# Will this change to a Trainium2 kernel pass its check?

The kernel runs 3 model parts in a row (switch, bloom560, glmedge) on the 8 cores of one Trainium2 chip. It is written with Tile and Bass and kept as a source tree under src/, which a build step joins into one file. The check builds it, runs it in the instruction-level simulator with the race detector on, and compares the outputs with a reference. The source before the change passes.

## The change

~~~diff
--- a/src/bloom560/attention.py
+++ b/src/bloom560/attention.py
@@ -4,6 +4,7 @@
     order = [(0, range(0, 4)), (1, range(0, 4)), (0, range(4, 8)), (1, range(7, 3, -1))]
     units = [(h, i, 128 * i + 128) for h, tiles in order for i in tiles]
     on_dve = (1, 3, 5, 7, 9, 13)
+    fill = range(10, 16)
     def __init__(self, k, projections):
         super().__init__(k)
         a, self.projections = k.a, projections
--- a/src/common/exchange.py
+++ b/src/common/exchange.py
@@ -66,7 +66,8 @@
         pieces = lambda rows: rows.rearrange("r j f -> r (j f)").rearrange("r (c e) -> c r e", e=2048)
         sync = self.k.nc.sync
         if len(self.parts) > 1:
-            sync.dma_start(out=rows[:, 1:, :, :], in_=every[:, 1:, :, :])
+            out, in_ = (x.rearrange("b r j f -> (r j) b f") for x in (rows[:, 1:, :, :], every[:, 1:, :, :]))
+            sync.dma_start(out=out, in_=in_)
             return
         for b in range(4):
             sync.dma_start(out=pieces(rows[b, 1:, :, :]), in_=pieces(every[b, 1:, :, :]))
--- a/src/common/softmax.py
+++ b/src/common/softmax.py
@@ -14,6 +14,7 @@
 class Units:
     key = values = s = p = pt = nat = negm = rec = back = None
     units = on_dve = ()
+    fill = ()
     def __init__(self, k):
         self.k, self.t, self.last = k, {}, len(self.units) - 1
     def wait(self, engine, *key):
@@ -32,6 +33,8 @@
         if u >= 2:
             self.wait(nc.tensor, "max", u - 2)
         out = k.a.bank(2 * (u % 2), 2)
+        if u in self.fill:
+            warm(k, 2 * (u % 2), 1)
         for x in range(0, n, 512):
             last = nc.tensor.matmul(out[:, x : min(n, x + 512)], self.q(head, tile), self.key[:, x : min(n, x + 512)], start=True, stop=True)
         self.t["score", u] = k.pe, k.pe(last)
--- a/src/switch/route.py
+++ b/src/switch/route.py
@@ -39,6 +39,7 @@
     dve(v.tensor_copy(a.nrow[:, 1:2], ps[:, 17:18]))
 def gated(k):
     a, v = k.a, k.nc.vector
+    k.dve.wait(v, k.dve.n)
     for h in range(2):
         sel, selg = (x[:, h, :].rearrange("p (c j) -> p c j", c=8) for x in (a.sel, a.selg))
         last = v.tensor_tensor(selg, sel, a.gown[:].unsqueeze(2).broadcast_to([128, 8, 16]), op=ALU.mult)
--- a/src/switch/sections.py
+++ b/src/switch/sections.py
@@ -96,19 +96,20 @@
         masked = route.masks(k)
         outproj.begin(k)
         touch(k, pe="wo1", act="sent", dve="h1", bank=6, spare=5)
+        counted = route.count(k, masked)
         outproj.project_own(k, 0)
-        counted = route.count(k, masked)
+        route.sender(k, counted)
         outproj.project_own(k, 1)
-        route.sender(k, counted)
+        route.gated(k)
+        ready = route.receiver(k)
         outproj.select(k, outproj.project_shared(k))
         finished(k, k.act, "sent")
         finished(k, k.dve, "sent")
-        warm(k, 6, 4)
+        warm(k, 6, 2)
         rows = columns.turn_rest(k, a.bank(7)[:, 420:])
+        route.turn(k, ready)
+        columns.copy_rest(k, a.bank(7)[:, 420:], rows)
         warm(k, 6, 6)
-        route.gated(k)
-        route.turn(k, route.receiver(k))
-        columns.copy_rest(k, a.bank(7)[:, 420:], rows)
 def expert(k):
     nc, a = k.nc, k.a
     with section(
@@ -119,7 +120,6 @@
         pool="hid1 alibi2",
     ):
         touch(k, pe="compact", act="hc relu1", dve="hid1", spare=5)
-        warm(k, 6, 2)
         tail = k.pool(nc.gpsimd.memset(a.hid1[:, :, experts.SLOTS :], 0.0))
         rest(k, "sent")
         got_down = load.load_expert(k, "down")
@@ -131,5 +131,5 @@
         for _ in aside:
             pass
         experts.expand(k, hid, experts.down(k, hid, tail, got_down))
-        warm(k, 2, 8)
+        warm(k, 2, 4)
 
~~~

## Review

The diff moves route.count, route.sender, route.gated, route.receiver, route.turn and columns.copy_rest inside one section of src/switch/sections.py. What order of calls, touches and finished marks stands around that hunk before the change?

~~~text
$ cat -n src/switch/sections.py | sed -n '60,136p'
60	        for i in range(4, 8):
61	            x.square(i)
62	        x.rstd(2)
63	        x.rstd(3)
64	        for i in range(4, 8):
65	            x.scale(i)
66	            if i % 2:
67	                x.turn(i // 2)
68	        k.dve.wait(nc.gpsimd, k.dve.n)
69	        ones = k.pool(nc.gpsimd.memset(a.v1[:, :, :, 64:65], 1.0))
70	        late = constants.build(k)
71	        k.pool.wait(nc.gpsimd, k.pool(nc.gpsimd.memset(a.got1a[:], 0.0)))
72	        k.pool.wait(nc.gpsimd, k.pool(nc.gpsimd.memset(a.wo1[64:128, 4:8, :], 0.0)))
73	        prepare.zero(k)
74	        keys = [qkv.keys(k, 0, first_k, on_act=True)]
75	        queries = qkv.queries(k, 0, first_q, on_act=True)
76	        for b in range(3):
77	            x.out(1, b)
78	        second_k = qkv.project(k, qkv.K, 1, x)
79	        k.pool.wait(nc.vector, first)
80	        own = qkv.own(k, 0, queries)
81	        keys.append(qkv.keys(k, 1, second_k, on_act=True))
82	        for ticket in got_b:
83	            nc.vector.wait_ge(*ticket)
84	        k.pool.wait(nc.tensor, got_w[qkv.V])
85	        attention.Attention(k, x, ones, {0: [*keys, (k.dve, own)]}, late).run()
86	def dispatch(k):
87	    a = k.a
88	    with section(
89	        k, "switch_dispatch",
90	        pe="ps ident selg compact xo got1a got1b wo1 sel h1 zeros below mown owner mine ones split blocks nrowb six eight sloperow",
91	        act="ps zeros junk_s rr h1",
92	        dve="ps gown mown rank sel pos16 selg gall mall sums mine owner split nrow nrowb cnt row16 val compact count comb expand h1 rr colv ba2 bx2",
93	    ):
94	        rest(k, "mix1b")
95	        bloom_load.load_qkv(k)
96	        masked = route.masks(k)
97	        outproj.begin(k)
98	        touch(k, pe="wo1", act="sent", dve="h1", bank=6, spare=5)
99	        outproj.project_own(k, 0)
100	        counted = route.count(k, masked)
101	        outproj.project_own(k, 1)
102	        route.sender(k, counted)
103	        outproj.select(k, outproj.project_shared(k))
104	        finished(k, k.act, "sent")
105	        finished(k, k.dve, "sent")
106	        warm(k, 6, 4)
107	        rows = columns.turn_rest(k, a.bank(7)[:, 420:])
108	        warm(k, 6, 6)
109	        route.gated(k)
110	        route.turn(k, route.receiver(k))
111	        columns.copy_rest(k, a.bank(7)[:, 420:], rows)
112	def expert(k):
113	    nc, a = k.nc, k.a
114	    with section(
115	        k, "switch_experts",
116	        pe="ps sent_in compact hc w_e_gate w_e_up hid1 w_e_down expand eo zeros",
117	        act="ps zeros colv hc relu1 eo back wraw2 wqkv2",
118	        dve="ps colv cnt ncmax flag hc relu1 hid1 eo back alibi2 wqkv2 wext2",
119	        pool="hid1 alibi2",
120	    ):
121	        touch(k, pe="compact", act="hc relu1", dve="hid1", spare=5)
122	        warm(k, 6, 2)
123	        tail = k.pool(nc.gpsimd.memset(a.hid1[:, :, experts.SLOTS :], 0.0))
124	        rest(k, "sent")
125	        got_down = load.load_expert(k, "down")
126	        bloom_load.load_out_projection(k)
127	        bloom_load.load_up(k, (0, 1))
128	        ready = experts.compaction(k)
129	        aside = chain(prepare.alongside(k), route.overflow(k))
130	        hid = experts.gate_up(k, ready, aside)
131	        for _ in aside:
132	            pass
133	        experts.expand(k, hid, experts.down(k, hid, tail, got_down))
134	        warm(k, 2, 8)
~~~

The hunk runs masks, begin, touch, project_own(0), count, project_own(1), sender, select(project_shared), finished twice, warm, turn_rest, warm, gated, turn(receiver), copy_rest; the change moves count and sender one projection earlier each, and gated and receiver before select. From the route calls in that hunk: which banks, tickets and waits do the functions of src/switch/route.py use?

~~~text
$ cat -n src/switch/route.py | sed -n '1,80p'
1	import concourse.bass as bass
2	from src.common.arena import BF
3	from src.common.kernel import ALU, AX, src
4	from src.switch.config import SLOTS, WINDOW
5	def load_gates(k):
6	    g, st, a = k.ins["switch_gates"], k.stream, k.a
7	    st.load(a.gall, a.gall[:], g[:, :].rearrange("(p i) c -> p i c", i=8))
8	    st.load(a.gown, a.gown[:], src(g, k.pid_sp * 256, (2048, 4), (8, 32), (1, 8)))
9	def masks(k):
10	    a, v, dve = k.a, k.nc.vector, k.dve
11	    v.tensor_scalar(a.mown[:], a.gown[:], 0.0, None, op0=ALU.not_equal)
12	    dve.wait(v, dve(v.tensor_scalar(a.mall[:], a.gall[:], 0.0, None, op0=ALU.not_equal)))
13	    dve.wait(v, dve(v.tensor_reduce(a.sums[:], a.mall[:].rearrange("p i c -> p c i"), axis=AX.X, op=ALU.add)))
14	    v.tensor_copy(a.mine[:, 0:1], a.sums[:, bass.ds(k.pid, 1)])
15	    return dve(v.tensor_tensor(a.split[:], a.owner[:, :, 0:8], a.sums[:].unsqueeze(1).broadcast_to([128, 8, 8]), op=ALU.mult))
16	def count(k, masked):
17	    nc, a, ps = k.nc, k.a, k.a.bank(7)
18	    k.dve.wait(nc.tensor, masked)
19	    nc.tensor.matmul(ps[:, 0:8], a.below[:], a.mown[:], start=True, stop=True)
20	    nc.tensor.matmul(ps[:, 16:17], a.owner[:].rearrange("p d j -> p (d j)"), a.mine[:, 0:1], start=True, stop=True)
21	    return k.pe(nc.tensor.matmul(ps[0:1, 64:128], a.ones[:, 0:1], a.split[:].rearrange("p r c -> p (r c)"), start=True, stop=True))
22	def sender(k, counted):
23	    nc, a, v, dve, pe, ps = k.nc, k.a, k.nc.vector, k.dve, k.pe, k.a.bank(7)
24	    pe.wait(v, counted)
25	    dve(v.tensor_copy(a.nrowb[:, 0:1], ps[:, 16:17]))
26	    v.tensor_copy(a.nrow[:, 0:1], ps[:, 16:17])
27	    v.tensor_copy(a.cnt[0:1, :], ps[0:1, 64:128])
28	    ranks = dve(v.scalar_tensor_tensor(a.rank[:], ps[:, 0:8], 1.0, a.mown[:], op0=ALU.add, op1=ALU.mult))
29	    dve.wait(nc.tensor, ranks)
30	    before = pe(nc.tensor.matmul(ps[:, 17:18], a.blocks[:], a.nrowb[:, 0:1], start=True, stop=True))
31	    dve.wait(v, ranks)
32	    dve.wait(v, dve(v.tensor_scalar(a.rank[:], a.rank[:], -1.0, None, op0=ALU.add)))
33	    wide = lambda x: x.unsqueeze(2).broadcast_to([128, 8, 16])
34	    for h in range(2):
35	        sel, pos = a.sel[:, h, :].rearrange("p (c j) -> p c j", c=8), a.pos16[:, h, :].unsqueeze(1).broadcast_to([128, 8, 16])
36	        last = v.tensor_tensor(sel, wide(a.rank[:]), pos, op=ALU.is_equal)
37	    dve(last)
38	    pe.wait(v, before)
39	    dve(v.tensor_copy(a.nrow[:, 1:2], ps[:, 17:18]))
40	def gated(k):
41	    a, v = k.a, k.nc.vector
42	    for h in range(2):
43	        sel, selg = (x[:, h, :].rearrange("p (c j) -> p c j", c=8) for x in (a.sel, a.selg))
44	        last = v.tensor_tensor(selg, sel, a.gown[:].unsqueeze(2).broadcast_to([128, 8, 16]), op=ALU.mult)
45	    return k.dve(last)
46	def receiver(k):
47	    a, v, dve = k.a, k.nc.vector, k.dve
48	    dve.wait(v, dve.n)
49	    v.tensor_scalar(a.val[:, 0, :], a.row16[:], a.nrow[:, 0:1], None, op0=ALU.is_lt)
50	    dve.wait(v, dve(v.tensor_scalar(a.val[:, 1, :], a.row16[:], a.nrow[:, 1:2], 1.0, op0=ALU.add, op1=ALU.add)))
51	    dve.wait(v, dve(v.tensor_tensor(a.val[:, 0, :], a.val[:, 0, :], a.val[:, 1, :], op=ALU.mult)))
52	    dve.wait(v, dve(v.tensor_scalar(a.val[:, 0, :], a.val[:, 0, :], -1.0, None, op0=ALU.add)))
53	    v.tensor_scalar(a.compact[:, 0, :], a.count[:], a.val[:, 0, 0:1], None, op0=ALU.is_equal)
54	    return dve(v.tensor_scalar(a.compact[:, 1, :], a.count[:], a.val[:, 0, 1:2], None, op0=ALU.is_equal))
55	def overflow(k):
56	    a, v, dve = k.a, k.nc.vector, k.dve
57	    one = lambda i: a.ncmax[0:1, i : i + 1]
58	    dve.wait(v, dve.n)
59	    v.tensor_reduce(one(9), a.cnt[0:1, :], axis=AX.X, op=ALU.max)
60	    dve.wait(v, dve(v.tensor_reduce(a.ncmax[0:1, 0:8], a.cnt[0:1, :].rearrange("p (r c) -> p c r", c=8), axis=AX.X, op=ALU.add)))
61	    dve.wait(v, dve(v.tensor_reduce(one(8), a.ncmax[0:1, 0:8], axis=AX.X, op=ALU.max)))
62	    dve.wait(v, dve(v.tensor_scalar(one(8), one(8), float(SLOTS), None, op0=ALU.is_gt)))
63	    dve.wait(v, dve(v.tensor_scalar(one(9), one(9), float(WINDOW), None, op0=ALU.is_gt)))
64	    dve.wait(v, dve(v.tensor_tensor(one(10), one(8), one(9), op=ALU.max)))
65	    dve(v.tensor_copy(a.flag[0:1, 0:1], one(10)))
66	    yield
67	def turn(k, ready):
68	    nc, a, v = k.nc, k.a, k.nc.vector
69	    bank = a.bank(7, dtype=BF)
70	    k.dve.wait(nc.tensor, ready)
71	    for h in range(2):
72	        nc.tensor.transpose(bank[:, 128 * h : 128 * h + 128], a.selg[:, h, :], a.ident[:])
73	        for s in range(2):
74	            last = nc.tensor.transpose(bank[:, 256 + 256 * s + 128 * h : 384 + 256 * s + 128 * h], a.compact[:, h, 128 * s : 128 * s + 128], a.ident[:])
75	    k.pe.wait(v, k.pe(last))
76	    v.tensor_copy(a.comb[:].rearrange("p h t -> p (h t)"), bank[:, 0:256])
77	    k.dve(v.tensor_copy(a.expand[:].rearrange("p s h t -> p (s h t)"), bank[:, 256:768]))
~~~

The lines answer: count and sender work in bank 7, columns 0:8, 16:18 and 64:128; gated now waits dve.n; receiver ends by writing compact; turn overwrites bank 7 up to bf16 column 768. From the hunk's outproj calls in src/switch/sections.py: which banks, ticket waits and tiles do begin, project_own, project_shared and select use, and does any rely on sender or gated coming at the old place?

~~~text
$ cat -n src/switch/outproj.py | sed -n '1,75p'
1	from src.common.arena import BF
2	from src.common.kernel import ACTF, ALU
3	from src.common.norm import mean_square
4	from src.common.warm import warm
5	from src.switch.config import D, EPS
6	WIDE = ((0, 512), (512, 768))
7	def begin(k):
8	    for lo, hi in WIDE:
9	        k.nc.tensor.matmul(k.a.ps[:, lo:hi], k.a.ident[:], k.a.xo[:, lo:hi], start=True, stop=False)
10	def project_own(k, i):
11	    lo, hi = WIDE[i]
12	    for r in range(8):
13	        k.nc.tensor.matmul(k.a.ps[:, lo:hi], k.a.got1a[:, r, :], k.a.wo1[:, r, lo:hi], start=False, stop=r == 7)
14	def project_shared(k):
15	    nc, a = k.nc, k.a
16	    ticks = []
17	    for lo, hi in WIDE:
18	        for r in range(8):
19	            rows = slice(64 * (r % 2), 64 * (r % 2) + 64)
20	            last = nc.tensor.matmul(a.ps[rows, lo:hi], a.got1b[64:128, r, :], a.wo1[64:128, r // 2, lo:hi], start=False, stop=r >= 6, skip_group_check=True)
21	        ticks.append(k.pe(last))
22	    return ticks
23	def select(k, ticks):
24	    nc, a, pe, act, dve = k.nc, k.a, k.pe, k.act, k.dve
25	    v, s = nc.vector, nc.scalar
26	    for i, (lo, hi) in enumerate(WIDE):
27	        pe.wait(s, ticks[i])
28	        squared = act(mean_square(nc, s, a.junk_s[:, lo:hi], a.ps[:, lo:hi], D, a.rr[:, i : i + 1]))
29	        if i == 0:
30	            act.wait(v, squared)
31	            first = dve(v.tensor_scalar(a.rr[:, 0:1], a.rr[:, 0:1], EPS, None, op0=ALU.add))
32	    act.wait(s, squared)
33	    dve.wait(s, first)
34	    act.wait(s, act(s.activation(a.rr[:, 1:2], a.rr[:, 1:2], ACTF.Ln, bias=a.rr[:, 0:1])))
35	    rstd = act(s.activation(a.rr[:, 0:1], a.rr[:, 1:2], ACTF.Exp, scale=-0.5))
36	    warm(k, 6, 4)
37	    act.wait(v, rstd)
38	    act.wait(s, rstd)
39	    wide = dve(v.tensor_scalar_mul(a.h1[:, 0:512], a.ps[:, 0:512], a.rr[:, 0:1]))
40	    act.wait(nc.tensor, act(s.activation(a.h1[:, 512:D], a.ps[:, 512:D], ACTF.Copy, scale=a.rr[:, 0:1])))
41	    for lo, hi in WIDE[::-1]:
42	        if lo == 0:
43	            dve.wait(nc.tensor, wide)
44	        for h, eng, c, copy in ((1, v, dve, v.tensor_copy), (0, s, act, s.copy)):
45	            rows = a.ps[:, 1024 * (h + 1) + lo : 1024 * (h + 1) + hi]
46	            pe.wait(eng, pe(nc.tensor.matmul(rows, a.sel[:, h, :], a.h1[:, lo:hi], start=True, stop=True)))
47	            c(copy(a.sent[:, h, lo:hi], rows))
~~~

The lines answer: begin, the two projections and select use banks 0 to 5, select's warm at line 36 writes bank 6, select reads a.sel at line 46 behind rstd and h1, and no line there needs gated late. Hazards now open: compact or selg sharing live bytes earlier, bank 7 reuse, fill in attention banks, and the rearrange in src/common/exchange.py. From that hunk: what shapes and strides do rows and every have, and who waits on the DMA?

~~~text
$ cat -n src/common/exchange.py | sed -n '1,80p'
1	from concourse import mybir
2	from concourse.replica_groups import get_cc_xor_peer_info
3	from src.common.arena import BF
4	from src.common.kernel import CORES
5	def exchange(k, parts, early=(), then=None, moves=(), **pattern):
6	    n, sent = len(parts), k.nc.gpsimd.remote_dma_broadcast_local_sem_inc * len(parts)
7	    outs = [out for out, _ in parts] + [every for _, every, _ in (*early, *moves)]
8	    with k.tc.collective(replica_groups=CORES, shared_outs=outs, sems=len(outs) + 1) as cc:
9	        local, sems = cc.sems[0], cc.sems[1:]
10	        if early:
11	            send_to_rank0(k, cc, early, sems[n:])
12	        for (out, in_), sem in zip(parts, sems):
13	            inc = cc.remote_dma_broadcast_einops(out, in_, remote_sem=sem, local_sem=local, **pattern)
14	            cc.wait_inc(sem, inc, acquire=[out])
15	        cc.wait_inc(local, sent, acquire_for_writing=[in_ for _, in_ in parts], block_collective=True)
16	        if then:
17	            then()
18	            send_to_rank0(k, cc, moves, sems[n + len(early) :])
19	def swap(k, first, moves, between, second):
20	    outs = [out for out, _ in first + second] + [every for _, every, _ in moves]
21	    with k.tc.collective(replica_groups=CORES, shared_outs=outs, sems=len(outs), stream="swap") as cc:
22	        n = len(first) + len(moves)
23	        swap_now(k, cc, first, cc.sems, moves)
24	        between()
25	        swap_now(k, cc, second, cc.sems[n:])
26	def swap_now(k, cc, pairs, sems, moves=()):
27	    for arm in k.tc.SwitchCoreId([mybir.EngineType.Pool], n=128):
28	        peer, back = (get_cc_xor_peer_info(x, 1, node_id_4=arm.node_id_4) for x in (arm.logical, arm.logical ^ 1))
29	        for (out, in_), sem in zip(pairs, sems):
30	            cc.remote_dma(out, in_, remote_sem=sem, pid=peer.peer_pid, routing_id=peer.peer_routing_id, dma_engine_mask=peer.peer_dma_mask)
31	        for (out, _), sem in zip(pairs, sems):
32	            cc.wait_inc(sem, back.peer_dma_mask.bit_count(), acquire=[out])
33	        move(cc, arm, moves, sems[len(pairs) :])
34	def on_rank0(k, work, *engines):
35	    for arm in k.tc.SwitchCoreId([mybir.EngineType.SP, *engines], n=128):
36	        if arm.logical % 8 == 0:
37	            work()
38	def send_to_rank0(k, cc, moves, sems):
39	    for arm in k.tc.SwitchCoreId([mybir.EngineType.Pool], n=128):
40	        move(cc, arm, moves, sems)
41	def move(cc, arm, moves, sems):
42	    rank = arm.logical % 8
43	    if rank:
44	        peer = get_cc_xor_peer_info(arm.logical, rank, node_id_4=arm.node_id_4)
45	        for (part, _, place), sem in zip(moves, sems):
46	            cc.remote_dma(place(rank), part, remote_sem=sem, pid=peer.peer_pid, routing_id=peer.peer_routing_id, dma_engine_mask=peer.peer_dma_mask)
47	    else:
48	        masks = [get_cc_xor_peer_info(arm.logical ^ r, r, node_id_4=arm.node_id_4).peer_dma_mask for r in range(1, 8)]
49	        for (_, every, _), sem in zip(moves, sems):
50	            cc.wait_inc(sem, sum(mask.bit_count() for mask in masks), acquire=[every])
51	class Rows:
52	    def __init__(self, k, tiles, out):
53	        rows, at, self.k, self.parts = out[:, :].rearrange("(b r j) f -> b r j f", b=4, r=8), 0, k, []
54	        for tile in tiles:
55	            n = tile.shape[1]
56	            self.parts.append((tile, k.nc.dram_tensor(f"{tile.name}_all", [4, 8, 32, n], BF), rows[:, :, :, at : at + n]))
57	            at += n
58	    def own(self):
59	        for tile, _, rows in self.parts:
60	            self.k.nc.sync.dma_start(out=rows[:, 0, :, :], in_=tile[:])
61	    def moves(self, i=0):
62	        tile, every, _ = self.parts[i]
63	        return [(tile[:], every[:, :, :, :], lambda rank: every[:, rank, :, :])]
64	    def store(self, i=0):
65	        _, every, rows = self.parts[i]
66	        pieces = lambda rows: rows.rearrange("r j f -> r (j f)").rearrange("r (c e) -> c r e", e=2048)
67	        sync = self.k.nc.sync
68	        if len(self.parts) > 1:
69	            sync.dma_start(out=rows[:, 1:, :, :], in_=every[:, 1:, :, :])
70	            return
71	        for b in range(4):
72	            sync.dma_start(out=pieces(rows[b, 1:, :, :]), in_=pieces(every[b, 1:, :, :]))
73	class Blocks:
74	    def __init__(self, k, tiles, out):
75	        self.k, self.tiles, self.out = k, tiles, out
76	    def own(self):
77	        for tile, _, cols in self.tiles:
78	            self.k.nc.scalar.dma_start(out=self.out[0:16, cols], in_=tile[0:16, :])
79	    def moves(self):
80	        place = lambda every: lambda rank: every[16 * rank : 16 * rank + 16, :]
~~~

From the diff hunk in src/common/softmax.py: before the new warm at a unit's scores, which waits free the bank pair 2 * (u % 2), who reads the scores of unit u - 2, and do those readers finish before warm writes?

~~~text
$ cat -n src/common/softmax.py | sed -n '1,80p'
1	from src.common.arena import BF
2	from src.common.kernel import ACTF, ALU
3	from src.common.warm import warm
4	COLUMNS = (slice(0, 65), slice(65, 130))
5	def spread(half, i, n, turned):
6	    if n == 4:
7	        return [(half.rearrange("p s (b j) -> p b s j", b=2), turned.rearrange("p (b s j) -> p b s j", b=2, s=8))]
8	    pairs, at = [], 0
9	    while n:
10	        m, b, s = 2 - i % 2 if n > 1 else 1, i // 2, 4 * (i % 2)
11	        pairs.append((half[:, s : s + 4 * m, 32 * b : 32 * b + 32], turned[:, at : at + 128 * m].rearrange("p (s j) -> p s j", j=32)))
12	        i, n, at = i + m, n - m, at + 128 * m
13	    return pairs
14	class Units:
15	    key = values = s = p = pt = nat = negm = rec = back = None
16	    units = on_dve = ()
17	    def __init__(self, k):
18	        self.k, self.t, self.last = k, {}, len(self.units) - 1
19	    def wait(self, engine, *key):
20	        counter, tick = self.t[key]
21	        counter.wait(engine, tick)
22	    def place(self, u):
23	        return self.units[u][1] % 4
24	    def mixed(self, u):
25	        return (6 + u // 4 % 2 if u < self.last else 7 - u // 4 % 2), self.place(u)
26	    def halves(self, u):
27	        n = self.units[u][2] // 128
28	        mid = (n + 1) // 2 if u == self.last else n
29	        return [(i, lo, hi, bank) for i, lo, hi, bank in ((0, 0, mid, 4 + u % 2), (1, mid, n, 0)) if lo < hi]
30	    def score(self, u):
31	        k, nc, (head, tile, n) = self.k, self.k.nc, self.units[u]
32	        if u >= 2:
33	            self.wait(nc.tensor, "max", u - 2)
34	        out = k.a.bank(2 * (u % 2), 2)
35	        for x in range(0, n, 512):
36	            last = nc.tensor.matmul(out[:, x : min(n, x + 512)], self.q(head, tile), self.key[:, x : min(n, x + 512)], start=True, stop=True)
37	        self.t["score", u] = k.pe, k.pe(last)
38	    def maximum(self, u):
39	        k, v, (head, tile, n) = self.k, self.k.nc.vector, self.units[u]
40	        self.wait(v, "score", u)
41	        if u >= 2:
42	            self.wait(v, "exp", u - 2, 0)
43	        self.t["max", u] = k.dve, k.dve(v.tensor_tensor_reduce(
44	            out=self.s[:, u % 2, 0:n], in0=k.a.bank(2 * (u % 2), 2)[:, 0:n], in1=self.bias(head, tile, n), scale=-1.0, scalar=3.0e38,
45	            op0=ALU.add, op1=ALU.min, accum_out=self.negm[:, u : u + 1],
46	        ))
47	    def exp(self, u):
48	        k, s = self.k, self.k.nc.scalar
49	        self.wait(s, "max", u)
50	        if u >= 2:
51	            self.wait(s, "turn", u - 2, 0)
52	        for i, lo, hi, _ in self.halves(u):
53	            x = slice(128 * lo, 128 * hi)
54	            self.t["exp", u, i] = k.act, k.act(s.activation(self.p[:, u % 2, x], self.s[:, u % 2, x], ACTF.Exp, bias=self.negm[:, u : u + 1], scale=-1.0))
55	    def turn(self, u, only=slice(None)):
56	        k, nc = self.k, self.k.nc
57	        for i, lo, hi, bank in self.halves(u)[only]:
58	            self.wait(nc.tensor, "exp", u, i)
59	            if u >= 2:
60	                self.wait(nc.tensor, *(("max", u - 1) if i else ("copy", u - 2, 0)))
61	            for j in range(lo, hi):
62	                last = nc.tensor.transpose(k.a.bank(bank, dtype=BF)[:, 128 * (j - lo) : 128 * (j - lo) + 128], self.weights(self.p[:, u % 2, :], j), k.a.ident[:])
63	            self.t["turn", u, i] = k.pe, k.pe(last)
64	    def copy(self, u):
65	        k, nc = self.k, self.k.nc
66	        on_dve = u in self.on_dve or u == self.last
67	        eng, c, copy = (nc.vector, k.dve, nc.vector.tensor_copy) if on_dve else (nc.scalar, k.act, nc.scalar.copy)
68	        for i, lo, hi, bank in self.halves(u):
69	            self.wait(eng, "turn", u, i)
70	            if u >= 2 and not i:
71	                self.wait(eng, "mix", u - 2)
72	            self.t["copy", u, i] = c, c(copy(self.pt[:, u % 2, 128 * lo : 128 * hi], k.a.bank(bank, dtype=BF)[:, 0 : 128 * (hi - lo)]))
73	    def mix(self, u):
74	        k, nc, (bank, place), taken = self.k, self.k.nc, self.mixed(u), COLUMNS[self.units[u][0]]
75	        if u % 4 == 0 and u >= 8:
76	            self.wait(nc.tensor, "sent", u - 8)
77	        if u == self.last:
78	            self.wait(nc.tensor, "sent", u - 7)
79	        out, v, n = k.a.bank(bank)[:, 128 * place : 128 * place + 65], self.values[:].rearrange("p j h e -> p j (h e)"), self.units[u][2] // 128
80	        for i, lo, hi, _ in self.halves(u):
~~~

The reads answer: scores of u - 2 are read by maximum, which line 33 waits for ahead of the new warm; r and j of rows and every have strides in ratio 32, so they can merge; no waiter on the store showed. From warm, fill and turn_rest in the diff: where are warm and fill defined or used, and what does warm read?

~~~text
$ grep -rnE '\bfill\b|def warm|warm\(|copy_rest|turn_rest|def (touch|finished|rest|section)\b|\.zeros\b' src
src/bloom560/sections.py:20:        k.act.wait(k.nc.scalar, k.act(k.nc.scalar.activation(k.a.y0b[:, 767:768], k.a.zeros[:, 0:1], ACTF.Copy)))
src/bloom560/sections.py:21:        warm(k, 4, 2)
src/bloom560/sections.py:38:        warm(k, 3, 10)
src/bloom560/sections.py:56:        warm(k, 2, 4)
src/bloom560/sections.py:102:        warm(k, 3, 10)
src/bloom560/front.py:30:    warm(k, 4, 12)
src/bloom560/outproj.py:25:    warm(k, 3, 5)
src/bloom560/prepare.py:25:        last = g.affine_select(out=out, in_=out, pattern=[[-1, 1024]], compare_op=ALU.is_ge, fill=-BIG, base=896, channel_multiplier=1)
src/switch/sections.py:23:        warm(k, 3, 12)
src/switch/sections.py:44:        warm(k, 3, 5)
src/switch/sections.py:106:        warm(k, 6, 4)
src/switch/sections.py:107:        rows = columns.turn_rest(k, a.bank(7)[:, 420:])
src/switch/sections.py:108:        warm(k, 6, 6)
src/switch/sections.py:111:        columns.copy_rest(k, a.bank(7)[:, 420:], rows)
src/switch/sections.py:122:        warm(k, 6, 2)
src/switch/sections.py:134:        warm(k, 2, 8)
src/switch/outproj.py:36:    warm(k, 6, 4)
src/common/warm.py:2:def warm(k, bank, n):
src/common/warm.py:5:        k.nc.tensor.matmul(out, k.a.zeros[:, 0:128], k.a.zeros[:], start=True, stop=True)
src/common/warm.py:6:def touch(k, pe="", act="", dve="", bank=7, spare=6):
src/common/warm.py:9:        nc.tensor.matmul(k.a.bank(bank)[0:1, 0:1], column(name), k.a.zeros[:, 0:1], start=True, stop=True)
src/common/warm.py:14:            last = eng.activation(cell, k.a.zeros[rows, 0:1], ACTF.Copy) if eng is nc.scalar else eng.memset(cell, 0.0)
src/common/stream.py:28:def rest(k, name):
src/common/order.py:16:def finished(k, counter, *names):
src/common/order.py:19:def section(k, name, **uses):
src/common/constants.py:19:def ramp(k, tile, fill, compare, pattern, base=0, step=1):
src/common/constants.py:20:    return k.nc.gpsimd.affine_select(out=tile, in_=tile, pattern=pattern, compare_op=compare, fill=fill, base=base, channel_multiplier=step)
src/common/constants.py:24:    g.memset(a.zeros[:], 0.0)
src/common/columns.py:29:def turn_rest(k, out):
src/common/columns.py:36:def copy_rest(k, out, tick):
src/common/softmax.py:134:        warm(self.k, 1, 1)
src/common/softmax.py:141:        warm(self.k, 1, 5)
src/glmedge/sections.py:15:        warm(k, 3, 9)
src/glmedge/sections.py:18:        warm(k, 3, 3)
src/glmedge/sections.py:23:        warm(k, 3, 2)
src/glmedge/front.py:10:    pool(g.affine_select(out=a.strip3[:], in_=a.strip3[:], pattern=[[-2, 240]], compare_op=ALU.not_equal, fill=1.0, base=223, channel_multiplier=1))
~~~

From gated, receiver and turn in src/switch/route.py, which now run earlier: where in src/ are selg, compact, comb, val and expand placed, and which tiles are named next to them, so that an earlier write could hit live bytes?

~~~text
$ grep -rnE '\b(selg|compact|val|nrow|pos16|row16|sent_in|gown)\b' src
src/switch/experts.py:11:            last = chain(nc, outs[t], ((a.sent_in[:, h, t::KT], a.compact[:, h, 0:SLOTS]) for h in range(2)))
src/switch/fallback.py:25:    nc.vector.tensor_copy(a.fgate[:], a.gown[:, bass.ds(e, 1)])
src/switch/sections.py:16:        dve="ps counti row16 colv x1all junk_v r1 h1t side k1 qf1 qa1 qb1 bias_a bias_b s1 negm1 pt1 rec1 nat1 mix1b",
src/switch/sections.py:90:        pe="ps ident selg compact xo got1a got1b wo1 sel h1 zeros below mown owner mine ones split blocks nrowb six eight sloperow",
src/switch/sections.py:92:        dve="ps gown mown rank sel pos16 selg gall mall sums mine owner split nrow nrowb cnt row16 val compact count comb expand h1 rr colv ba2 bx2",
src/switch/sections.py:116:        pe="ps sent_in compact hc w_e_gate w_e_up hid1 w_e_down expand eo zeros",
src/switch/sections.py:121:        touch(k, pe="compact", act="hc relu1", dve="hid1", spare=5)
src/switch/route.py:8:    st.load(a.gown, a.gown[:], src(g, k.pid_sp * 256, (2048, 4), (8, 32), (1, 8)))
src/switch/route.py:11:    v.tensor_scalar(a.mown[:], a.gown[:], 0.0, None, op0=ALU.not_equal)
src/switch/route.py:26:    v.tensor_copy(a.nrow[:, 0:1], ps[:, 16:17])
src/switch/route.py:35:        sel, pos = a.sel[:, h, :].rearrange("p (c j) -> p c j", c=8), a.pos16[:, h, :].unsqueeze(1).broadcast_to([128, 8, 16])
src/switch/route.py:39:    dve(v.tensor_copy(a.nrow[:, 1:2], ps[:, 17:18]))
src/switch/route.py:43:        sel, selg = (x[:, h, :].rearrange("p (c j) -> p c j", c=8) for x in (a.sel, a.selg))
src/switch/route.py:44:        last = v.tensor_tensor(selg, sel, a.gown[:].unsqueeze(2).broadcast_to([128, 8, 16]), op=ALU.mult)
src/switch/route.py:49:    v.tensor_scalar(a.val[:, 0, :], a.row16[:], a.nrow[:, 0:1], None, op0=ALU.is_lt)
src/switch/route.py:50:    dve.wait(v, dve(v.tensor_scalar(a.val[:, 1, :], a.row16[:], a.nrow[:, 1:2], 1.0, op0=ALU.add, op1=ALU.add)))
src/switch/route.py:51:    dve.wait(v, dve(v.tensor_tensor(a.val[:, 0, :], a.val[:, 0, :], a.val[:, 1, :], op=ALU.mult)))
src/switch/route.py:52:    dve.wait(v, dve(v.tensor_scalar(a.val[:, 0, :], a.val[:, 0, :], -1.0, None, op0=ALU.add)))
src/switch/route.py:53:    v.tensor_scalar(a.compact[:, 0, :], a.count[:], a.val[:, 0, 0:1], None, op0=ALU.is_equal)
src/switch/route.py:54:    return dve(v.tensor_scalar(a.compact[:, 1, :], a.count[:], a.val[:, 0, 1:2], None, op0=ALU.is_equal))
src/switch/route.py:72:        nc.tensor.transpose(bank[:, 128 * h : 128 * h + 128], a.selg[:, h, :], a.ident[:])
src/switch/route.py:74:            last = nc.tensor.transpose(bank[:, 256 + 256 * s + 128 * h : 384 + 256 * s + 128 * h], a.compact[:, h, 128 * s : 128 * s + 128], a.ident[:])
src/switch/plan.py:20:        ("sel", [2, 128], BF), ("comb", [2, 128], BF), ("compact", [2, 256], BF), ("expand", [2, 2, 128], BF),
src/switch/plan.py:21:        ("sent_in", [2, 768], BF), ("back_in", [2, 768], BF),
src/switch/plan.py:42:    ("pos16", [2, 16], F32),
src/switch/plan.py:43:    ("row16", [2], F32),
src/switch/plan.py:45:    ("gown", [8], BF), ("gall", [8, 8], BF), ("mown", [8], BF), ("mall", [8, 8], BF), ("sums", [8], F32), ("mine", [8], BF), ("owner", [8, 16], BF), ("split", [8, 8], BF),
src/switch/plan.py:46:    ("rank", [8], F32), ("val", [2, 2], F32), ("nrow", [2], F32), ("nrowb", [2], BF), ("cnt", [64], F32), ("selg", [2, 128], BF), ("ncmax", [12], F32), ("flag", [2], I32), end=WU2 + 65_536,
src/schedule.py:16:        exchange(k, [(a.sent_in[:], a.sent[:])], rearrange=ROWS, sizes=dict(j=16))
src/common/constants.py:18:ALL = "side ident flip below blocks ones zeros count pos16 counti row16 same16 owner"
src/common/constants.py:39:    dve(v.tensor_copy(a.row16[:, 0:2], a.counti[:, 253:255]))
src/common/constants.py:52:    pool.wait(g, pool(g.tensor_copy(a.pos16[:].rearrange("p a j -> p (a j)"), a.counti[:, 0:32])))
src/common/constants.py:53:    g.tensor_scalar(a.same16[:], a.count[:, 0:16], a.row16[:, 0:1], None, op0=ALU.is_equal)
src/common/constants.py:54:    pool.wait(g, pool(g.tensor_scalar(a.owner[:], a.count[:, 0:8].unsqueeze(2).broadcast_to([128, 8, 16]), a.row16[:, 1:2], None, op0=ALU.is_equal)))
src/common/constants.py:55:    return pool(g.tensor_scalar(a.row16[:, 1:2], a.row16[:, 0:1], 16.0, None, op0=ALU.add))
~~~

The grep answers: fill is no method or tile name in src/ that collides, src/common/warm.py line 5 reads a.zeros, and src/switch/plan.py lines 20, 42 to 46 place compact, comb, expand, selg, val and nrow. From there: which base addresses and ends do these groups have, and which other groups lie on the same bytes, so that the earlier selg and compact writes could hit live data?

~~~text
$ cat -n src/switch/plan.py | sed -n '1,62p'
1	from src.common.arena import A0, BF, F32, I32, W0, WU2, stack
2	from src.switch.config import SLOTS
3	E0 = W0
4	N0 = WU2 + 37_376
5	PLAN = {
6	    **stack(E0, ("w_e_gate", [6, 1536], BF), ("w_e_up", [6, 1536], BF), ("w_e_down", [12, 768], BF), end=WU2),
7	    **stack(N0, ("w_raw", [3, 6, 192], BF), ("six", [1032], BF), ("eight", [1024], BF), end=N0 + 11_520),
8	    **stack(N0 + 11_520, ("wo1", [8, 768], BF), end=WU2 + 65_536),
9	    **stack(WU2 + 28_672, ("xo", [768], BF)),
10	    **stack(WU2 + 30_720, ("bias_a", [1920], BF), ("bias_b", [1408], BF), end=N0),
11	    **stack(A0, ("x1all", [8, 768], BF), ("h1t", [6, 1024], BF)),
12	    **stack(A0, ("s1", [2, 1024], F32), ("p1", [2, 1024], BF), ("nat1", [4, 64], BF)),
13	    **stack(WU2 + 24_576, ("pt1", [2, 1024], BF)),
14	    **stack(A0 + 45_088, ("qf1", [1024], BF), end=A0 + 48_160),
15	    **stack(A0 + 24_576, ("qa1", [1024], BF), ("k1", [1024], BF), ("v1", [8, 2, 65], BF), ("qb1", [512], BF), ("mix1a", [8, 128], BF), ("got1a", [8, 128], BF)),
16	    **stack(A0 + 22_016, ("mix1b", [8, 64], BF)),
17	    **stack(A0 + 42_016, ("got1b", [8, 64], BF)),
18	    **stack(
19	        A0 + 35_872,
20	        ("sel", [2, 128], BF), ("comb", [2, 128], BF), ("compact", [2, 256], BF), ("expand", [2, 2, 128], BF),
21	        ("sent_in", [2, 768], BF), ("back_in", [2, 768], BF),
22	    ),
23	    **stack(WU2 + 21_504, ("junk_v", [768], BF), ("junk_s", [768], BF)),
24	    **stack(
25	        A0,
26	        ("h1", [768], BF), ("sent", [2, 768], BF), ("hc", [6, SLOTS], BF), ("hid1", [12, 192], BF), ("eo", [2, 768], BF),
27	        ("back", [2, 768], BF), ("relu1", [2, SLOTS], F32), end=A0 + 22_016,
28	    ),
29	    **stack(
30	        A0 + 48_160,
31	        ("r1", [8], F32), ("negm1", [12], F32), ("rec1", [4], F32), ("rr", [2], F32), end=A0 + 48_640,
32	    ),
33	}
34	FALLBACK = stack(
35	    A0 + 18_912,
36	    ("ft", [6, 128], BF), ("facc", [768], F32), ("fw", [2, 6, 128], BF), ("fd", [768], BF), ("frelu", [128], F32),
37	    ("fhid", [128], BF), ("fgate", [1], F32), ("fterm", [2, 768], BF), end=A0 + 35_872,
38	)
39	ROUTE = stack(
40	    WU2 + 61_184,
41	    ("count", [256], F32),
42	    ("pos16", [2, 16], F32),
43	    ("row16", [2], F32),
44	    ("counti", [256], I32),
45	    ("gown", [8], BF), ("gall", [8, 8], BF), ("mown", [8], BF), ("mall", [8, 8], BF), ("sums", [8], F32), ("mine", [8], BF), ("owner", [8, 16], BF), ("split", [8, 8], BF),
46	    ("rank", [8], F32), ("val", [2, 2], F32), ("nrow", [2], F32), ("nrowb", [2], BF), ("cnt", [64], F32), ("selg", [2, 128], BF), ("ncmax", [12], F32), ("flag", [2], I32), end=WU2 + 65_536,
47	)
~~~

From columns.turn_rest and columns.copy_rest in the hunk, defined at lines 29 and 36 of src/common/columns.py: which columns of bank 7 do they use, which engine writes and reads them, and what does tick wait on, with turn between the two as before?

~~~text
$ cat -n src/common/columns.py | sed -n '1,50p'
1	from src.common.arena import BF
2	from src.common.stream import bunch
3	SIXES, EIGHTS = ("bloom560_g_a", "bloom560_b_a", "switch_g_m", "switch_g_a"), ("bloom560_g_m", "bloom560_b_m", "glmedge_g_m", "glmedge_g_m")
4	EXT, EIGHT, SLOPE = 24, 36, 68
5	QUADS, ROWS = "bloom560_b_up", ("bloom560_b_q", "bloom560_b_k", "bloom560_b_v")
6	AT = {QUADS: 0} | {name: 16 + i for i, name in enumerate(ROWS)}
7	NT = 16 + len(ROWS)
8	def load_sixes(k):
9	    vec = {name: k.ins[name][:] for name in SIXES}
10	    return bunch(k, [(k.a.six, k.a.six[i : i + 1, 0 : vec[name].shape[0]], vec[name].unsqueeze(0)) for i, name in enumerate(SIXES)])
11	def load_rest(k):
12	    a, st, ins = k.a, k.stream, k.ins
13	    for i, name in enumerate(EIGHTS[:2]):
14	        st.load(a.eight, a.eight[i : i + 1, :], ins[name][:].unsqueeze(0))
15	    st.load(a.eight, a.eight[2:4, :], ins["glmedge_g_m"][:].rearrange("(h f) -> h f", h=2))
16	    st.load(a.sloperow, a.sloperow[0:1, :], ins["bloom560_slope"][:].unsqueeze(0))
17	    for i, name in enumerate(ROWS):
18	        st.load(a.vrows, a.vrows[i : i + 1, :], ins[name][:].unsqueeze(0))
19	    st.load(a.vquads, a.vquads[0:4, :], ins[QUADS][:].rearrange("(c f) -> c f", c=4))
20	def put(k, out, at, rows, x, m=128):
21	    return k.nc.tensor.matmul(out[0:m, at : at + rows], x, k.a.ident[0:rows, 0:rows], start=True, stop=True)
22	def turn_sixes(k, out):
23	    for i in range(6):
24	        last = put(k, out, 4 * i, 4, k.a.six[0:4, i:768:6])
25	    return k.pe(last)
26	def copy_sixes(k, out, tick):
27	    k.pe.wait(k.nc.vector, tick)
28	    return k.dve(k.nc.vector.tensor_copy(k.a.colv[:, 0:EXT], out[:, 0:EXT]))
29	def turn_rest(k, out):
30	    a = k.a
31	    for i in range(6):
32	        put(k, out, EXT + 2 * i, 2, a.six[0:2, 768 + i : 768 + i + 6 * 42 + 1 : 6], 43)
33	    for i in range(8):
34	        put(k, out, EIGHT + 4 * i, 4, a.eight[0:4, i::8])
35	    return k.pe(k.nc.tensor.matmul(out[:, SLOPE : SLOPE + 2], a.ones[0:1, :], a.sloperow[0:1, :], start=True, stop=True))
36	def copy_rest(k, out, tick):
37	    a, v = k.a, k.nc.vector
38	    k.pe.wait(v, tick)
39	    v.tensor_copy(a.colv[0:43, EXT:EIGHT], out[0:43, EXT:EIGHT])
40	    v.tensor_copy(a.bx2[0:43, :], out[0:43, EXT + 1 : EIGHT : 2])
41	    v.tensor_copy(a.ba2[:], a.colv[:, 1:EXT:4])
42	    return k.dve(v.tensor_copy(a.colv[:, EIGHT:], out[:, EIGHT : SLOPE + 2]))
43	def six(a, name, i):
44	    at = 4 * i + SIXES.index(name)
45	    return a.colv[:, at : at + 1]
46	def ext(a, name, i):
47	    at = EXT + 2 * i + SIXES.index(name)
48	    return a.colv[0:43, at : at + 1]
49	def eight(a, name, i, half=0):
50	    at = EIGHT + 4 * i + EIGHTS.index(name) + half
~~~

From warm and touch in the hunk, defined in src/common/warm.py: which columns of the given bank does warm write, from which tile, and which waits do touch's arguments, with spare and bank, place on the engines before count now reads its tiles?

~~~text
$ cat -n src/common/warm.py | sed -n '1,30p'
1	from src.common.kernel import ACTF
2	def warm(k, bank, n):
3	    out = k.a.bank(bank) if isinstance(bank, int) else bank
4	    for _ in range(n):
5	        k.nc.tensor.matmul(out, k.a.zeros[:, 0:128], k.a.zeros[:], start=True, stop=True)
6	def touch(k, pe="", act="", dve="", bank=7, spare=6):
7	    nc, column = k.nc, k.a.first_column
8	    for name in pe.split():
9	        nc.tensor.matmul(k.a.bank(bank)[0:1, 0:1], column(name), k.a.zeros[:, 0:1], start=True, stop=True)
10	    for names, eng, c, row in ((act, nc.scalar, k.act, 0), (dve, nc.vector, k.dve, 32)):
11	        cells = [column(name) for name in names.split()] + [k.a.bank(spare)[row : row + 1, 0:1]]
12	        for cell in cells:
13	            rows = slice(0, 128) if cell.shape[0] == 128 else slice(row, row + 1)
14	            last = eng.activation(cell, k.a.zeros[rows, 0:1], ACTF.Copy) if eng is nc.scalar else eng.memset(cell, 0.0)
15	        c.wait(eng, c(last))
16	    return k.dve.n
~~~

The reads answer: compact lies at A0 + 36,896 (35,872 + 512 + 512), behind got1a and clear of got1b at A0 + 42,016; turn_rest and copy_rest use bank 7 from fp32 column 444 (420 + 24), turn ends at bf16 768; warm writes a whole bank. From section and finished in the hunk, src/common/order.py: does a section wait for its tiles at entry, and which tick releases them?

~~~text
$ cat -n src/common/order.py | sed -n '1,60p'
1	from contextlib import contextmanager
2	class Counter:
3	    def __init__(self, tc, name, engine):
4	        self.sem, self.engine, self.n = tc.alloc_semaphore(name), engine, 0
5	        self.seen = {}
6	    def __call__(self, ins, by=1):
7	        ins.then_inc(self.sem, by)
8	        self.n += by
9	        return self.n
10	    def wait(self, engine, tick):
11	        if tick > self.seen.get(engine, 0):
12	            engine.wait_ge(self.sem, tick)
13	            self.seen[engine] = tick
14	    def reset(self):
15	        self.n, self.seen = 0, {}
16	def finished(k, counter, *names):
17	    k.early.setdefault((counter.sem, counter.n), []).extend(getattr(k.a, x)[:] for x in names)
18	@contextmanager
19	def section(k, name, **uses):
20	    counters = dict(pe=k.pe, act=k.act, dve=k.dve, pool=k.pool)
21	    for c in counters.values():
22	        c.reset()
23	    k.stream.reset()
24	    k.early, done = {}, {}
25	    with k.tc.tile_critical(name=name, done=done):
26	        yield
27	        for which, names in uses.items():
28	            c = counters[which]
29	            assert c.n, (name, which)
30	            done.setdefault((c.sem, c.n), []).extend(getattr(k.a, x)[:] for x in names.split())
31	        for key, tensors in (*k.early.items(), *k.stream.done.items()):
32	            done.setdefault(key, []).extend(tensors)
~~~

From the rearrange to (r j) b f in the src/common/exchange.py hunk: where do the libraries define rearrange for access patterns, and do the lines show a refusal of merged dimensions that are not contiguous, or a bound on DMA dimensions?

~~~text
$ grep -rnE 'def rearrange|cannot (merge|group|be merged|be grouped)|[Nn]ot (mergeable|contiguous)|non-?contiguous|dims? (must|exceed)|[Mm]ore than [0-9]+ dim|max_dims|MAX_DIMS|balance.*(ap|dma|DMA)|at most [0-9] dim' lib/concourse
(library or docs, not printed)
~~~

The reads answer: a section releases PE tiles at its last k.pe tick, with entry waits not shown; rearrange is a stub at lib/concourse/ap.pyi line 88, and a comment at line 381 of lib/concourse/kernels/einsum.py says that the method refuses to merge dimensions that are not contiguous. The closing warm now follows turn's tick and writes bank 6 after the release tick; line 121's touch uses spare bank 5. Does the changed kernel pass the check?

## Verdict

1. The change moves route.count and sender one projection earlier each, moves gated and receiver ahead of select, moves turn and copy_rest ahead of the last warm, alters warm counts, adds fill warms and permutes the store DMA.
2. Route order: count waits masked (route.py 18). The new wait on k.dve.n orders gated after the sel writes; receiver waits dve.n (48), which covers gated and nrow; turn waits ready (70). Sender and select wait on PE work queued earlier, so no cycle shows.
3. Bank 7: turn writes bf16 columns 0 to 767, which is fp32 0 to 383; turn_rest starts at fp32 444. Ready follows sender's reads. Closed.
4. SBUF: compact starts at A0 + 36,896, past got1a and below got1b at A0 + 42,016 (plan.py 15 to 22); selg has its own place (46). Closed within that plan.
5. Fill: warm follows line 33's wait for the maximum of u - 2; the score matmul then overwrites the bank on the same engine. Closed on those lines.
6. Store: both sides get the same permutation, with r stride 32 times j stride; rearrange's acceptance is open, likely fine.
7. The greatest risk is the final warm: it follows the last k.pe tick (order.py 28 to 30), so no PE tick of the section covers its bank 6 writes. The touch at line 121 uses spare bank 5; the bank 6 users in src/switch/experts.py were not read. This is open, likely harmless.

Forecast: passes.

## The check

~~~text
tile_stack_switch_bloom560_glmedge.py: 40 modules, 1843 lines
Relative error of output 0 in the simulator: 4.141e-03
Relative error of output 1 in the simulator: 6.897e-03
Relative error of output 2 in the simulator: 8.034e-03
1 passed
~~~

## What the pass rests on

The run answers that the change passes with three outputs within tolerance. The wait that the change adds ahead of gated's read of sel is the likely decisive guard, since sender's later waits named older ticks. From that wait in the diff: do the docs say that back-to-back instructions on one engine overlap, and that the detector reports them?

~~~text
$ grep -rnE 'same.engine|RaceCondition|pipelin.*(engine|write)|in.order' docs
(library or docs, not printed)
~~~

From gated in the diff, whose only neighbours on the vector engine are sender and receiver: which waits stand in src/switch/route.py now, and does the added line occur once?

~~~text
$ grep -rnE 'wait\(' src/switch/route.py
12:    dve.wait(v, dve(v.tensor_scalar(a.mall[:], a.gall[:], 0.0, None, op0=ALU.not_equal)))
13:    dve.wait(v, dve(v.tensor_reduce(a.sums[:], a.mall[:].rearrange("p i c -> p c i"), axis=AX.X, op=ALU.add)))
18:    k.dve.wait(nc.tensor, masked)
24:    pe.wait(v, counted)
29:    dve.wait(nc.tensor, ranks)
31:    dve.wait(v, ranks)
32:    dve.wait(v, dve(v.tensor_scalar(a.rank[:], a.rank[:], -1.0, None, op0=ALU.add)))
38:    pe.wait(v, before)
42:    k.dve.wait(v, k.dve.n)
49:    dve.wait(v, dve.n)
51:    dve.wait(v, dve(v.tensor_scalar(a.val[:, 1, :], a.row16[:], a.nrow[:, 1:2], 1.0, op0=ALU.add, op1=ALU.add)))
52:    dve.wait(v, dve(v.tensor_tensor(a.val[:, 0, :], a.val[:, 0, :], a.val[:, 1, :], op=ALU.mult)))
53:    dve.wait(v, dve(v.tensor_scalar(a.val[:, 0, :], a.val[:, 0, :], -1.0, None, op0=ALU.add)))
59:    dve.wait(v, dve.n)
61:    dve.wait(v, dve(v.tensor_reduce(a.ncmax[0:1, 0:8], a.cnt[0:1, :].rearrange("p (r c) -> p c r", c=8), axis=AX.X, op=ALU.add)))
62:    dve.wait(v, dve(v.tensor_reduce(one(8), a.ncmax[0:1, 0:8], axis=AX.X, op=ALU.max)))
63:    dve.wait(v, dve(v.tensor_scalar(one(8), one(8), float(SLOTS), None, op0=ALU.is_gt)))
64:    dve.wait(v, dve(v.tensor_scalar(one(9), one(9), float(WINDOW), None, op0=ALU.is_gt)))
65:    dve.wait(v, dve(v.tensor_tensor(one(10), one(8), one(9), op=ALU.max)))
71:    k.dve.wait(nc.tensor, ready)
76:    k.pe.wait(v, k.pe(last))
~~~

The searches answer: line 325 of the vector engine page gives two cases measured on trn2, with relaxed ordering (the default) and two consecutive vector operations that no semaphore separates, where the second read stale bytes of the first despite the drain: a per-partition scalar from tensor_reduce, and the tail of a tile read by tensor_copy; a semaphore, one vector operation in between or forced strict ordering each removed it; no detector rule showed; line 42 of src/switch/route.py is the added wait and occurs once. With that line removed, does the run report a race on sel between sender's write and gated's read?

The wait at src/switch/route.py line 42 orders sender's is_equal writes of sel (line 36, ticked at line 37) before gated's multiply reads sel at line 45 on the same vector engine. Line 31 waits for ranks and line 32 for the decrement, both ticks older than sel's; line 38 waits for a tensor matmul that itself waited for ranks. Without line 42 no wait between lines 36 and 44 reaches the sel tick, because select with its later waits now follows gated. The race detector should report RaceCondition on sel, a read after write on the vector engine.

~~~diff
--- a/src/switch/route.py
+++ b/src/switch/route.py
@@ -39,7 +39,6 @@
     dve(v.tensor_copy(a.nrow[:, 1:2], ps[:, 17:18]))
 def gated(k):
     a, v = k.a, k.nc.vector
-    k.dve.wait(v, k.dve.n)
     for h in range(2):
         sel, selg = (x[:, h, :].rearrange("p (c j) -> p c j", c=8) for x in (a.sel, a.selg))
         last = v.tensor_tensor(selg, sel, a.gown[:].unsqueeze(2).broadcast_to([128, 8, 16]), op=ALU.mult)
~~~

The build should succeed and the simulator's race detector should stop the run with a RaceCondition on sel, between the is_equal write in sender and the multiply in gated, both on the vector engine.

~~~text
tile_stack_switch_bloom560_glmedge.py: 40 modules, 1842 lines
E   concourse.bass_interp.WorkerRaceCondition: Worker process crashed during simulation: 1 (exit code 1), 2 (exit code 1), 3 (exit code 1), 4 (exit code 1), 5 (exit code 1), 6 (exit code 1), 7 (exit code 1), 8 (exit code 1)
E   Worker 1 raised bass_rust.RaceCondition: Single-core race (core 0)
E   READ(timed_kernel/sel_132) without proper synchronization with prior op WRITE(timed_kernel/sel_132) which is DVE instruction #86, but this READ is only synchronized with DVE instructions through #85.
E   Prior Instruction I-1131 : DVE TensorTensor wait:S[dve]>=63 out=[dt.bfloat16@timed_kernel/sel_132_set:[[256, 128], [1, 128]]] in=[dt.float32@timed_kernel/rank_163_set:[[8, 128], [1, 8], [0, 16]], dt.float32@timed_kernel/pos16_152_set:[[32, 128], [0, 8], [1, 16]]] op=AluOpType.is_equal  layer=timed_kernel
E   Current Instruction I-1143 : DVE TensorTensor out=[dt.bfloat16@timed_kernel/selg_168_set:[[256, 128], [1, 128]]] in=[dt.bfloat16@timed_kernel/sel_132_set:[[256, 128], [1, 128]], dt.bfloat16@timed_kernel/gown_155_set:[[8, 128], [1, 8], [0, 16]]] op=AluOpType.mult  layer=timed_kernel
E   Prior WRITE AP: PhysicalAccessPattern(ap=[[256, 128], [1, 128]], offset=0, dtype=dt.bfloat16, dynamic_ap_info=None, memref='timed_kernel/sel_132', memsetref='timed_kernel/sel_132_set', shape_register=None, bass_ap=None)
E   Current READ AP: PhysicalAccessPattern(ap=[[256, 128], [1, 128]], offset=0, dtype=dt.bfloat16, dynamic_ap_info=None, memref='timed_kernel/sel_132', memsetref='timed_kernel/sel_132_set', shape_register=None, bass_ap=None)
E   Shadow view of prior WRITE:478
E   Shadow view of current READ:478
E   Prior Instruction Traceback:
E     File "test_sim_stack_switch_bloom560_glmedge.py", line 1161, in test_tile_stack_switch_bloom560_glmedge
E       _rtest()
E     File "test_sim_stack_switch_bloom560_glmedge.py", line 867, in test_tile_stack_switch_bloom560_glmedge
E       _ret = tile_stack_switch_bloom560_glmedge_kernel(tc, ins, outs)
E     File "src/main.py:32, in tile_stack_switch_bloom560_glmedge_kernel
E       schedule__run(k)
E     File "src/schedule.py:15, in schedule__run
E       switch_sections__dispatch(k)
E     File "src/switch/sections.py:101, in switch_sections__dispatch
E       switch_route__sender(k, counted)
E     File "src/switch/route.py:36, in switch_route__sender
E       last = v.tensor_tensor(sel, wide(a.rank[:]), pos, op=common_kernel__ALU.is_equal)
E   Current Instruction Traceback:
E     File "test_sim_stack_switch_bloom560_glmedge.py", line 1161, in test_tile_stack_switch_bloom560_glmedge
E       _rtest()
E     File "test_sim_stack_switch_bloom560_glmedge.py", line 867, in test_tile_stack_switch_bloom560_glmedge
E       _ret = tile_stack_switch_bloom560_glmedge_kernel(tc, ins, outs)
E     File "src/main.py:32, in tile_stack_switch_bloom560_glmedge_kernel
E       schedule__run(k)
E     File "src/schedule.py:15, in schedule__run
E       switch_sections__dispatch(k)
E     File "src/switch/sections.py:103, in switch_sections__dispatch
E       switch_route__gated(k)
E     File "src/switch/route.py:44, in switch_route__gated
E       last = v.tensor_tensor(selg, sel, a.gown[:].unsqueeze(2).broadcast_to([128, 8, 16]), op=common_kernel__ALU.mult)
E   caused by RuntimeError: in instruction I-1143: OpDebugInfo(OpDebugInfoData { op_name: None, tensorizer_id: None, filename: Some("tile_stack_switch_bloom560_glmedge.py"), lineno: Some(1514), bass_funcname: Some("switch_route__gated"), kernel_name: Some("test_tile_stack_switch_bloom560_glmedge:timed_kernel"), 
E   (The other workers' errors are in this exception's `raised`, and on stderr.)
1 failed
~~~

## Why

The change moves `gated` ahead of `select`, with only `project_own(k, 1)` between it and `sender`, and adds a wait of the vector engine on `k.dve.n` at line 42 of `src/switch/route.py`. That tick is set at line 39, after `sender`'s writes of `sel` at line 36, so `gated` reads `sel` behind them. With line 42 removed, the detector raised RaceCondition on `sel`: the write was DVE instruction #86, the read was synchronized only through #85. The runs do not isolate the other edits, such as the store's permutation, the fill warms and the closing warm. In these versions the read of `sel` in `gated` passed where waits covered the writes in `sender`, by line 42 or, before the change, through `select` (`src/switch/outproj.py`, lines 33 and 37), and raced where neither stood between.

Read before the verdict: src/switch/sections.py:60-136, src/switch/route.py:1-80, src/switch/outproj.py:1-75, src/common/exchange.py:1-80, src/common/softmax.py:1-80, src/switch/plan.py:1-62, src/common/columns.py:1-50, src/common/warm.py:1-30, src/common/order.py:1-60.
